# Will this change to a Trainium2 kernel pass its check?

The kernel runs 3 model parts in a row (pe, gru, lumina) on the 8 cores of one Trainium2 chip. It is written with Tile and Bass and kept as a source tree under src/, which a build step joins into one file. The check builds it, runs it in the instruction-level simulator with the race detector on, and compares the outputs with a reference. The source before the change passes.

## The change

~~~diff
--- a/src/common/softmax.py
+++ b/src/common/softmax.py
@@ -1,10 +1,12 @@
 from src.common.names import ACT, AXIS, P
 class Pass:
     def __init__(self, banks):
-        self.banks, self.count, self.written, self.read = banks, 0, {}, {}
+        self.banks, self.count, self.written, self.read, self.before = banks, 0, {}, {}, None
     def take(self, k):
         u = self.count
         self.count += 1
+        if u == 0 and self.before:
+            k.pe.after(*self.before)
         if u >= len(self.banks):
             k.pe.after(*self.read[u - len(self.banks)])
         return u, self.banks[u % len(self.banks)]
--- a/src/pe/attention.py
+++ b/src/pe/attention.py
@@ -63,18 +63,23 @@
     if h == 1:
         k.pool.after(k.dve, s.divided[job])
         k.x.scatter(f"mix{j}", sb.pe_mixall[:, :, own : own + each], sb.pe_mix[:, :, own : own + each])
-def begin(k, p):
+def begin(k, p, n):
     s = State()
     s.maxes = [call for job in JOBS for call in max_units(k, s, job)]
-    p.turns[1, 0].hold(k.pe)
+    for t in (0, 1):
+        p.turns[t, 1].hold(k.pe)
+    p.turns[0, 0].hold(k.pe)
     k.pe.after(k.pool, p.blank)
-    for which in range(2):
-        k.pe.after(k.act, p.raw[2, which])
+    k.pe.after(k.act, n.copied[TILES - 1])
+    early, s.max_ring = s.max_ring, softmax.Pass(BANKS_MAX[:1])
     for _ in range(4):
         s.maxes.pop(0)()
+    early.before, s.max_ring = s.max_ring.read[3], early
     return s
 def run(k, p, s):
     p.turns[2, 1].hold(k.pe)
+    for which in range(2):
+        k.pe.after(k.act, p.raw[2, which])
     tables.use(k, tables.ATTENTION)
     maxes = s.maxes
     units = [unit for job in JOBS for unit in units_of(job)]
--- a/src/pe/first.py
+++ b/src/pe/first.py
@@ -1,56 +1,105 @@
 from src.common import banks, rope, tables
 from src.pe import attention, norm, project
 from src.pe.config import CHUNKS, TILES, by_block
-PRODUCTS = {5: 0, 9: 1, 11: 2}
-ANGLES = {6: 0, 8: 1, 10: 2}
-ROTATE = {9: 0, 11: 1, 13: 2}
-IDLE = {2: 10, 3: 3, 4: 3, 5: 3, 10: 2}
+IDLE = {0: 10, 1: 3, 2: 3, 3: 3}
 def blank(k):
     nc, sb = k.nc, k.sb
     k.pool.chain(nc.gpsimd.memset(sb.pe_va[:, :, 64:192], 1.0))
     k.pool.chain(nc.gpsimd.memset(sb.pe_qa[64:128, :, :], 0.0))
     return k.pool.chain(nc.gpsimd.memset(sb.pe_ka[64:128, :, :], 1.0))
+class First:
+    def __init__(self, k, loads):
+        self.k, self.loads, self.n, self.p = k, loads, norm.Norm(), project.Chunks()
+        self.angles, self.marks, self.tables = rope.Tables(k.sb.pe_angx, project.BANK_SPARE), {}, {}
+    def stats(self, *tiles):
+        for t in tiles:
+            norm.stats(self.k, self.n, t, self.loads.x[t])
+            norm.rows(self.k, self.n, t)
+    def scale(self, t):
+        norm.scale(self.k, self.n, t)
+    def turn(self, t):
+        norm.turn(self.k, self.n, t, banks.of("tile"), project.BANK_SPARE, IDLE.get(t, 0))
+    def fold(self):
+        self.scaled, self.bias = project.fold(self.k, self.loads.qkv, self.loads.early)
+    def ready(self, i):
+        self.k.pe.after(self.k.act, self.n.copied[min(4 * i + 3, TILES - 1)])
+        self.k.pe.after(self.k.dve, self.scaled)
+    def product(self, i, which):
+        project.product(self.k, self.p, i, CHUNKS[i], which)
+    def value_product(self, i):
+        self.marks[i] = project.value_product(self.k, self.p, i, CHUNKS[i])
+    def values(self, i):
+        project.values(self.k, self.p, i, CHUNKS[i], self.marks[i], self.bias)
+    def spread(self, i):
+        sb, c = self.k.sb, CHUNKS[i]
+        self.loads.angles.done(self.k.pool)
+        self.make = self.angles.spread(self.k, [(sb.pe_angn[:, a, c[0] : c[0] + c[1]], by_block(out, c)) for a, out in enumerate((sb.pe_cosT, sb.pe_sinT))])
+    def table(self, i):
+        self.tables[i] = self.make()
+    def rotate(self, i, which, bank=None):
+        project.turn(self.k, self.p, i, CHUNKS[i], self.tables[i], which, bank)
 def run(k, loads):
-    sb = k.sb
-    n, p, marks = norm.Norm(), project.Chunks(), {}
-    angles = rope.Tables(sb.pe_angx, project.BANK_SPARE)
+    f = First(k, loads)
+    f.p.blank = blank(k)
     tables.use(k, tables.GATES)
     loads.consts.done(k.pe)
-    for t in range(TILES + 4):
-        if t < TILES:
-            norm.stats(k, n, t, loads.x[t])
-            norm.rows(k, n, t)
-        if 0 <= t - 1 < TILES:
-            norm.scale(k, n, t - 1)
-        if 0 <= t - 2 < TILES:
-            k.pe.after(k.act, angles.copied)
-            norm.turn(k, n, t - 2, banks.of("tile"), project.BANK_SPARE, IDLE.get(t, 0))
-        if t == 4:
-            scaled, bias = project.fold(k, loads.qkv, loads.early)
-        i = ANGLES.get(t)
-        if i is not None:
-            loads.angles.done(k.pool)
-            c = CHUNKS[i]
-            angles.add(k, [(sb.pe_angn[:, a, c[0] : c[0] + c[1]], by_block(out, c)) for a, out in enumerate((sb.pe_cosT, sb.pe_sinT))])
-        i = ROTATE.get(t)
-        if i is not None:
-            project.turn(k, p, i, CHUNKS[i], angles.copied, 1)
-            if i < 2:
-                project.turn(k, p, i, CHUNKS[i], angles.copied, 0)
-                project.values(k, p, i, CHUNKS[i], marks[i][2], bias)
-        i = PRODUCTS.get(t)
-        if i is not None:
-            marks[i] = project.products(k, p, i, CHUNKS[i], [(k.act, n.copied[t - 2]), (k.dve, scaled)])
-            project.raw(k, p, i, CHUNKS[i][3], marks[i])
-        if t == 8:
-            p.blank = blank(k)
-        if t == 12:
-            s = attention.begin(k, p)
-    k.norms, p.last, p.angles = n, marks[2][2], angles.copied
+    f.stats(0, 1)
+    for t in range(3):
+        f.scale(t)
+        f.turn(t)
+        f.stats(t + 2)
+    f.scale(3)
+    f.fold()
+    f.turn(3)
+    f.stats(5)
+    f.scale(4)
+    f.ready(0)
+    f.product(0, 1)
+    f.turn(4)
+    f.product(0, 0)
+    f.stats(6)
+    f.scale(5)
+    f.turn(5)
+    f.value_product(0)
+    f.stats(7)
+    f.scale(6)
+    f.turn(6)
+    f.spread(0)
+    f.stats(8)
+    f.scale(7)
+    f.turn(7)
+    f.table(0)
+    f.stats(9)
+    f.spread(1)
+    f.scale(8)
+    f.ready(1)
+    f.product(1, 1)
+    f.turn(8)
+    f.scale(9)
+    f.product(1, 0)
+    f.rotate(0, 1)
+    f.turn(9)
+    f.rotate(0, 0)
+    f.value_product(1)
+    f.values(0)
+    f.table(1)
+    f.spread(2)
+    f.rotate(1, 1)
+    f.ready(2)
+    f.product(2, 1)
+    s = attention.begin(k, f.p, f.n)
+    f.product(2, 0)
+    f.table(2)
+    f.rotate(1, 0)
+    f.values(1)
+    f.value_product(2)
+    f.rotate(2, 1)
+    p = f.p
+    k.norms, p.last, p.angles = f.n, f.marks[2], f.tables[2]
     def rest():
         k.pe.after(k.act, k.act.n)
-        project.turn(k, p, 2, CHUNKS[2], angles.copied, 0, project.BANK_SPARE)
-        project.values(k, p, 2, CHUNKS[2], marks[2][2], bias)
+        f.rotate(2, 0, project.BANK_SPARE)
+        f.values(2)
     p.rest = rest
     return p, s
 
--- a/src/pe/plan.py
+++ b/src/pe/plan.py
@@ -11,7 +11,7 @@
     ("pe_x", X_TILES, (P, 10, 1024), BF, "start", "qkv"),
     ("pe_hT", A0, (P, 8, 1280), BF, "start", "qkv"),
     ("pe_hn", W_DN + 32768, (P, 4, 1024), BF, "start", "qkv"),
-    ("pe_qb", A0 + 24576, (P, 2, 512), BF, "start", "qkv"),
+    ("pe_qb", A0 + 20736, (P, 2, 2, 512), BF, "start", "qkv"),
     ("pe_t1", A0 + 26624, (P, 2, 512), BF, "start", "qkv"),
     ("pe_t2", W_DN + 40960, (P, 2, 512), BF, "start", "qkv"),
     ("pe_cvb", A0 + 28672, (P, P), F32, "start", "qkv"),
--- a/src/pe/project.py
+++ b/src/pe/project.py
@@ -29,41 +29,34 @@
 class Chunks:
     def __init__(self):
         self.raw, self.turns, self.values = {}, {}, {}
-def products(k, s, i, chunk, ready):
+def product(k, s, i, chunk, which):
     nc, sb = k.nc, k.sb
     _, _, t0, n, _, _ = chunk
-    for line, mark in ready:
-        k.pe.after(line, mark)
-    marks = {}
-    for which, bank in ((1, BANK_K), (0, BANK_Q)):
-        ps = sb.bank(bank)[:, 0:n]
-        k.pe.after(k.act, s.raw.get((i - 1, which)))
-        for c in range(KC):
-            inst = nc.tensor.matmul(ps, lhsT=sb.w_qkv[:, which, c], rhs=sb.pe_hT[:, c, t0 : t0 + n], start=(c == 0), stop=(c == KC - 1))
-        marks[which] = k.pe.mark(inst)
+    ps = sb.bank((BANK_Q, BANK_K)[which])[:, 0:n]
+    k.pe.after(k.act, s.raw.get((i - 1, which)))
+    for c in range(KC):
+        inst = nc.tensor.matmul(ps, lhsT=sb.w_qkv[:, which, c], rhs=sb.pe_hT[:, c, t0 : t0 + n], start=(c == 0), stop=(c == KC - 1))
+    k.act.after(k.pe, k.pe.mark(inst))
+    before = s.turns.get((i - 2, which))
+    k.act.after(k.dve, before.raw if before else None)
+    s.raw[i, which] = k.act.mark(nc.scalar.activation(out=sb.pe_qb[:, i % 2, which, 0:n], in_=ps, func=ACT.Identity, bias=sb.v_cqk[:, which : which + 1], scale=1.0))
+def value_product(k, s, i, chunk):
+    nc, sb = k.nc, k.sb
+    _, _, t0, n, _, _ = chunk
     ps = sb.bank(BANK_V)[:, 0:n]
     k.pe.after(k.dve, s.values.get(i - 1))
     for t in range(n // P):
         for c in range(KC):
             at = t0 + t * P
             inst = nc.tensor.matmul(ps[:, t * P : (t + 1) * P], lhsT=sb.pe_hT[:, c, at : at + P], rhs=sb.w_qkv[:, 2, c], start=(c == 0), stop=(c == KC - 1))
-    marks[2] = k.pe.mark(inst)
-    return marks
-def raw(k, s, i, n, marks):
-    for which, bank in ((1, BANK_K), (0, BANK_Q)):
-        k.act.after(k.pe, marks[which])
-        before = s.turns.get((i - 1, which))
-        k.act.after(k.dve, before.raw if before else None)
-        s.raw[i, which] = k.act.mark(
-            k.nc.scalar.activation(out=k.sb.pe_qb[:, which, 0:n], in_=k.sb.bank(bank)[:, 0:n], func=ACT.Identity, bias=k.sb.v_cqk[:, which : which + 1], scale=1.0)
-        )
+    return k.pe.mark(inst)
 def turn(k, s, i, chunk, tables, which, bank=None):
     sb = k.sb
     _, _, t0, n, _, _ = chunk
     cols, dst = slice(t0, t0 + n), (sb.pe_qa, sb.pe_ka)[which]
     k.dve.after(k.act, tables)
     before, t1, t2 = s.turns.get((i - 1, which)), sb.pe_t1[:, which, 0:n], sb.pe_t2[:, which, 0:n]
-    mark = rope.products(k, sb.pe_qb[:, which, 0:n], (k.act, s.raw[i, which]), sb.pe_cosT[:, cols], sb.pe_sinT[:, cols], t1, t2, before.turned if before else None)
+    mark = rope.products(k, sb.pe_qb[:, i % 2, which, 0:n], (k.act, s.raw[i, which]), sb.pe_cosT[:, cols], sb.pe_sinT[:, cols], t1, t2, before.turned if before else None)
     if before:
         before.hold(k.pe)
     outs = [(slice(0, 64), dst[0:64, 0, cols], k.act), (slice(64, 128), dst[0:64, 1, cols], k.act)]
~~~

## Review

The change replaces the loop in src/pe/first.py by an explicit order, doubles the buffer pe_qb at a new offset, and adds a before mark to softmax.Pass. Which files does src/ contain, and where would the placements and rope helpers lie?

~~~text
$ wc -l src/*
     1 src/NAME
   206 src/build.py
    34 src/common/arena.py
    62 src/common/banks.py
    35 src/common/consts.py
    26 src/common/exchange.py
    29 src/common/lines.py
     7 src/common/names.py
    65 src/common/norm.py
    22 src/common/results.py
    52 src/common/rope.py
    12 src/common/sections.py
    52 src/common/softmax.py
     1 src/common/stages.py
    30 src/common/stream.py
     6 src/common/tables.py
    57 src/common/vectors.py
     4 src/common/warm.py
     5 src/gru/config.py
    48 src/gru/layer.py
    18 src/gru/load.py
    43 src/gru/output.py
    25 src/gru/plan.py
    49 src/gru/state.py
    85 src/gru/steps.py
    47 src/lumina/attention.py
    11 src/lumina/config.py
    51 src/lumina/enter.py
    51 src/lumina/fold.py
    20 src/lumina/layer.py
    25 src/lumina/load.py
    55 src/lumina/mlp.py
    44 src/lumina/mod.py
    43 src/lumina/output.py
    77 src/lumina/plan.py
    70 src/lumina/project.py
    29 src/lumina/reduce.py
    36 src/main.py
   101 src/pe/attention.py
    11 src/pe/config.py
    55 src/pe/first.py
    67 src/pe/layer.py
    32 src/pe/load.py
    64 src/pe/mlp.py
    42 src/pe/norm.py
    48 src/pe/output.py
    45 src/pe/plan.py
    81 src/pe/project.py
    62 src/schedule.py
  2141 total
~~~

The list shows src/common/rope.py, src/common/arena.py and src/pe/plan.py among the files. How does src/common/rope.py order its tables, and does it already hold a method spread for src/pe/first.py to call?

~~~text
$ cat -n src/common/rope.py | sed -n '1,52p'
1	from src.common.names import P
2	class Tables:
3	    def __init__(self, wide, bank):
4	        self.wide, self.bank, self.turned, self.copied = wide, bank, 0, 0
5	    def add(self, k, jobs):
6	        self.spread(k, jobs)()
7	    def spread(self, k, jobs):
8	        nc, sb = k.nc, k.sb
9	        k.pool.after(k.pe, self.turned)
10	        for i, (angles, _) in enumerate(jobs):
11	            n = angles.shape[1]
12	            for h in range(2):
13	                src = angles.unsqueeze(3).broadcast_to([P, n, 32, 2])
14	                spread = k.pool.mark(nc.gpsimd.tensor_copy(self.wide[:, 4 * i : 4 * i + n, h], src))
15	        return lambda: self.turn(k, jobs, spread)
16	    def turn(self, k, jobs, spread):
17	        nc, sb = k.nc, k.sb
18	        k.pe.after(k.pool, spread)
19	        k.pe.after(k.act, self.copied)
20	        ps = sb.bank_bf(self.bank)
21	        for i, (angles, _) in enumerate(jobs):
22	            for t in range(angles.shape[1]):
23	                src = self.wide[:, 4 * i + t].rearrange("p h i two -> p (h i two)")
24	                inst = nc.tensor.transpose(ps[:, (4 * i + t) * P : (4 * i + t + 1) * P], src, sb.k_ident[:, :])
25	        self.turned = k.pe.mark(inst)
26	        k.act.after(k.pe, self.turned)
27	        for i, (angles, out) in enumerate(jobs):
28	            cols = ps[:, 4 * i * P : (4 * i + angles.shape[1]) * P]
29	            self.copied = k.act.mark(nc.scalar.copy(out, cols.rearrange("p (t c b) -> p t c b", c=8, b=16)))
30	        return self.copied
31	class Turn:
32	    def __init__(self, raw, turned, read):
33	        self.raw, self.turned, self.read = raw, turned, read
34	    def hold(self, line):
35	        for pair in self.read:
36	            line.after(*pair)
37	def products(k, raw, raw_mark, cos, sin, t1, t2, free):
38	    k.dve.after(*raw_mark)
39	    k.dve.after(k.pe, free)
40	    k.nc.vector.tensor_mul(t1, raw, cos)
41	    return k.dve.mark(k.nc.vector.tensor_mul(t2, raw, sin))
42	def add(k, mark, bank, n, t1, t2, outs):
43	    nc, sb = k.nc, k.sb
44	    ps = sb.bank(bank)[:, 0:n]
45	    k.pe.after(k.dve, mark)
46	    nc.tensor.matmul(ps, lhsT=sb.k_ident[:, :], rhs=t1, start=True, stop=False)
47	    turned = k.pe.mark(nc.tensor.matmul(ps, lhsT=sb.k_turn[:, :], rhs=t2, start=False, stop=True))
48	    read = []
49	    for rows, dst, line in outs:
50	        line.after(k.pe, turned)
51	        read.append((line, line.mark((nc.scalar.copy if line is k.act else nc.vector.tensor_copy)(dst, ps[rows]))))
52	    return Turn(mark, turned, read)
~~~

The file list alone did not show placements. Which tensors lie in src/pe/plan.py near offset A0 + 20736, and over which stages is each of them live?

~~~text
$ cat -n src/pe/plan.py | sed -n '1,45p'
1	from src.common.names import BF, F32, P
2	W_QKV, W_O, W_UP, W_DN, A0 = 4096, 10240, 26624, 92160, 157696
3	X_TILES = W_DN + 45056
4	DN_HEAD = 16
5	ROWS = (
6	    ("w_qkv", W_QKV, (P, 3, 8, P), BF, "start", "qkv"),
7	    ("w_o", W_O, (P, 8, 1024), BF, "start", "wo"),
8	    ("w_up", W_UP, (P, 8, 8, 512), BF, "start", "up"),
9	    ("w_dn", W_DN, (P, DN_HEAD, 1024), BF, "start", "down"),
10	    ("w_dn_tail", W_DN + DN_HEAD * 2048, (P, 32 - DN_HEAD, 1024), BF, "att", "down"),
11	    ("pe_x", X_TILES, (P, 10, 1024), BF, "start", "qkv"),
12	    ("pe_hT", A0, (P, 8, 1280), BF, "start", "qkv"),
13	    ("pe_hn", W_DN + 32768, (P, 4, 1024), BF, "start", "qkv"),
14	    ("pe_qb", A0 + 24576, (P, 2, 512), BF, "start", "qkv"),
15	    ("pe_t1", A0 + 26624, (P, 2, 512), BF, "start", "qkv"),
16	    ("pe_t2", W_DN + 40960, (P, 2, 512), BF, "start", "qkv"),
17	    ("pe_cvb", A0 + 28672, (P, P), F32, "start", "qkv"),
18	    ("pe_qa", A0 + 29184, (P, 2, 1280), BF, "start", "att"),
19	    ("pe_ka", A0 + 34304, (P, 2, 1280), BF, "start", "att"),
20	    ("pe_va", A0 + 39424, (P, 10, 256), BF, "start", "att"),
21	    ("pe_cosT", A0 + 44544, (P, 1280), BF, "start", "qkv"),
22	    ("pe_sinT", A0 + 47104, (P, 1280), BF, "start", "qkv"),
23	    ("pe_mixall", A0 + 49664, (P, 8, 160), BF, "start", "wo"),
24	    ("v_bqkv", A0 + 53504, (1, 3, P), BF, "start", "qkv"),
25	    ("pe_angn", A0 + 52224, (P, 2, 10, 32), BF, "start", "qkv"),
26	    ("pe_angx", W_DN + 43008, (P, 8, 2, 32, 2), BF, "start", "qkv"),
27	    ("pe_PT0", A0, (P, 10, 512), BF, "att", "att"),
28	    ("pe_PT1", A0 + 10240, (P, 10, 512), BF, "att", "att"),
29	    ("pe_m2", A0 + 20480, (P, 2, 4, 2), F32, "att", "att"),
30	    ("pe_m1", A0 + 20608, (P, 2, 4), BF, "att", "att"),
31	    ("pe_ln", A0 + 20672, (P, 512), F32, "att", "att"),
32	    ("pe_rl", A0 + 22720, (P, 512), F32, "att", "att"),
33	    ("pe_mix", A0 + 24768, (P, 8, 160), BF, "att", "wo"),
34	    ("pe_xo", A0 + 44544, (P, 2, 1024), BF, "att", "att"),
35	    ("pe_xT", A0 + 52224, (P, 8, 160), BF, "att", "wo"),
36	    ("pe_x2", A0, (P, 8, 160), F32, "wo", "down"),
37	    ("pe_x2b", A0 + 5120, (P, 8, 160), BF, "wo", "wo"),
38	    ("pe_c", A0 + 7680, (P, 8, 160), F32, "wo", "wo"),
39	    ("pe_sq", A0 + 12800, (P, 8, 160), BF, "wo", "wo"),
40	    ("pe_h2", A0 + 15360, (P, 8, 160), BF, "wo", "up"),
41	    ("pe_rstd", A0 + 17920, (P, 2, 160), F32, "wo", "wo"),
42	    ("pe_hid", A0 + 29184, (P, 32, 160), BF, "up", "down"),
43	    ("pe_y0", A0 + 19200, (P, 8, 160), BF, "down", "l_att"),
44	    ("pe_y0n", A0 + 21760, (P, 2, 1024), BF, "down", "l_qkv"),
45	)
~~~

The file list alone did not show the projection code. What are the banks BANK_Q, BANK_K, BANK_V and BANK_SPARE, and how do turn and values in src/pe/project.py wait?

~~~text
$ cat -n src/pe/project.py | sed -n '1,80p'
1	from src.common import banks, rope
2	from src.common.names import ACT, ALU, P
3	from src.pe.config import KC
4	BANK_Q, BANK_K, BANKS_TURN, BANK_V, BANK_SPARE = (banks.of(n) for n in ("q", "k", "pair", "v", "spare"))
5	def fold(k, weights, early):
6	    nc, sb = k.nc, k.sb
7	    weights.done(k.pe)
8	    early.done(k.pe)
9	    ps, pv = sb.bank(BANK_Q), sb.bank(BANK_K)[:, 0:P]
10	    for i in range(2):
11	        for c in range(KC):
12	            nc.tensor.matmul(ps[:, i : i + 1], lhsT=sb.w_qkv[:, i, c], rhs=sb.v_ba[:, c : c + 1], start=(c == 0), stop=False)
13	        inst = nc.tensor.matmul(ps[:, i : i + 1], lhsT=sb.v_bqkv[:, i], rhs=sb.k_ones[0:1, 0:1], start=False, stop=True)
14	    qk = k.pe.mark(inst)
15	    for c in range(KC):
16	        nc.tensor.matmul(pv, lhsT=sb.v_ba[:, c : c + 1].broadcast_to([P, P]), rhs=sb.w_qkv[:, 2, c], start=(c == 0), stop=False)
17	    v = k.pe.mark(nc.tensor.matmul(pv, lhsT=sb.k_ones[0:1, :], rhs=sb.v_bqkv[:, 2], start=False, stop=True))
18	    early.done(k.dve)
19	    gains = k.dve.mark(nc.vector.tensor_copy(sb.v_gaf[:, :], sb.v_ga[:, :]))
20	    k.dve.after(k.pe, qk)
21	    nc.vector.tensor_copy(sb.v_cqk[:, :], ps[:, 0:2])
22	    k.act.after(k.pe, v)
23	    bias = k.act.mark(nc.scalar.copy(sb.pe_cvb[:, :], pv))
24	    k.dve.after(k.pe, v)
25	    k.dve.after(k.dve, gains)
26	    for c in range(KC):
27	        inst = nc.vector.tensor_scalar_mul(sb.w_qkv[:, :, c], sb.w_qkv[:, :, c], sb.v_gaf[:, c : c + 1])
28	    return k.dve.mark(inst), bias
29	class Chunks:
30	    def __init__(self):
31	        self.raw, self.turns, self.values = {}, {}, {}
32	def products(k, s, i, chunk, ready):
33	    nc, sb = k.nc, k.sb
34	    _, _, t0, n, _, _ = chunk
35	    for line, mark in ready:
36	        k.pe.after(line, mark)
37	    marks = {}
38	    for which, bank in ((1, BANK_K), (0, BANK_Q)):
39	        ps = sb.bank(bank)[:, 0:n]
40	        k.pe.after(k.act, s.raw.get((i - 1, which)))
41	        for c in range(KC):
42	            inst = nc.tensor.matmul(ps, lhsT=sb.w_qkv[:, which, c], rhs=sb.pe_hT[:, c, t0 : t0 + n], start=(c == 0), stop=(c == KC - 1))
43	        marks[which] = k.pe.mark(inst)
44	    ps = sb.bank(BANK_V)[:, 0:n]
45	    k.pe.after(k.dve, s.values.get(i - 1))
46	    for t in range(n // P):
47	        for c in range(KC):
48	            at = t0 + t * P
49	            inst = nc.tensor.matmul(ps[:, t * P : (t + 1) * P], lhsT=sb.pe_hT[:, c, at : at + P], rhs=sb.w_qkv[:, 2, c], start=(c == 0), stop=(c == KC - 1))
50	    marks[2] = k.pe.mark(inst)
51	    return marks
52	def raw(k, s, i, n, marks):
53	    for which, bank in ((1, BANK_K), (0, BANK_Q)):
54	        k.act.after(k.pe, marks[which])
55	        before = s.turns.get((i - 1, which))
56	        k.act.after(k.dve, before.raw if before else None)
57	        s.raw[i, which] = k.act.mark(
58	            k.nc.scalar.activation(out=k.sb.pe_qb[:, which, 0:n], in_=k.sb.bank(bank)[:, 0:n], func=ACT.Identity, bias=k.sb.v_cqk[:, which : which + 1], scale=1.0)
59	        )
60	def turn(k, s, i, chunk, tables, which, bank=None):
61	    sb = k.sb
62	    _, _, t0, n, _, _ = chunk
63	    cols, dst = slice(t0, t0 + n), (sb.pe_qa, sb.pe_ka)[which]
64	    k.dve.after(k.act, tables)
65	    before, t1, t2 = s.turns.get((i - 1, which)), sb.pe_t1[:, which, 0:n], sb.pe_t2[:, which, 0:n]
66	    mark = rope.products(k, sb.pe_qb[:, which, 0:n], (k.act, s.raw[i, which]), sb.pe_cosT[:, cols], sb.pe_sinT[:, cols], t1, t2, before.turned if before else None)
67	    if before:
68	        before.hold(k.pe)
69	    outs = [(slice(0, 64), dst[0:64, 0, cols], k.act), (slice(64, 128), dst[0:64, 1, cols], k.act)]
70	    s.turns[i, which] = rope.add(k, mark, BANKS_TURN[which] if bank is None else bank, n, t1, t2, outs)
71	def values(k, s, i, chunk, mark, bias):
72	    nc, sb = k.nc, k.sb
73	    _, _, t0, n, _, _ = chunk
74	    ps = sb.bank(BANK_V)[:, 0:n].rearrange("p (t f) -> p t f", f=P)
75	    a, tiles = t0 // P, n // P
76	    k.dve.after(k.pe, mark)
77	    k.dve.after(k.act, bias)
78	    for h, at in ((0, 0), (1, 192)):
79	        add = sb.pe_cvb[:, 64 * h : 64 * h + 64].unsqueeze(1).broadcast_to([P, tiles, 64])
80	        inst = nc.vector.tensor_tensor(out=sb.pe_va[:, a : a + tiles, at : at + 64], in0=ps[:, :, 64 * h : 64 * h + 64], in1=add, op=ALU.add)
~~~

The file list alone did not show the attention code. What does begin in src/pe/attention.py wait for before its four max units, and which banks do these units take?

~~~text
$ cat -n src/pe/attention.py | sed -n '1,80p'
1	from src.common import banks, softmax, tables
2	from src.common.names import AXIS, P
3	from src.pe.config import CHUNKS, SCALE, TILES
4	PIECES = ((0, 640), (640, 640))
5	BANKS_MAX, BANKS_SCORE, BANKS_OUT = banks.of("max")[::2], banks.of("score"), banks.of("out")
6	JOBS = [(j, h) for j in range(len(CHUNKS)) for h in range(2)]
7	LEAD = 1
8	LATER = (1, 3)
9	class State:
10	    def __init__(self):
11	        self.max_ring, self.score_ring = softmax.Pass(BANKS_MAX), softmax.Pass(BANKS_SCORE)
12	        self.rows, self.scored, self.weighed, self.inverse, self.divided = {}, {}, {}, {}, {}
13	def max_units(k, s, job):
14	    sb, nc = k.sb, k.nc
15	    j, h = job
16	    _, _, t0, n, _, _ = CHUNKS[j]
17	    tiles = n // P
18	    def unit(t, i):
19	        k0, width = PIECES[i]
20	        softmax.max_unit(k, s.max_ring, sb.pe_qa[:, h, t0 + t * P : t0 + (t + 1) * P], sb.pe_ka[:, h], k0, width, sb.pe_m2[:, h, t, i : i + 1])
21	    def finish():
22	        m = sb.pe_m1[:, h, 0:tiles]
23	        k.dve.after(*s.max_ring.read[s.max_ring.count - 1])
24	        mark = k.dve.mark(nc.vector.reduce_max(out=m, in_=sb.pe_m2[:, h, 0:tiles], axis=AXIS.X))
25	        s.rows[job] = softmax.max_rows(k, m, mark, tiles, s.max_ring, sb.pe_qa[64:65, h, t0 : t0 + n], k.dve)
26	    return [lambda t=t, i=i: unit(t, i) for i in range(2) for t in range(tiles)] + [finish]
27	def units_of(job):
28	    tiles = 512 // CHUNKS[job[0]][3]
29	    return [(job, t, tiles) for t in range(0, TILES, tiles)]
30	def score(k, s, job, t, tiles):
31	    sb, (j, h) = k.sb, job
32	    _, _, t0, n, _, _ = CHUNKS[j]
33	    probs = (sb.pe_PT0, sb.pe_PT1)[h]
34	    if t == 0:
35	        k.pe.after(k.dve, s.rows[job])
36	    free = (k.pe, s.weighed.get((j - 1, h, t + tiles - 1)))
37	    keys = [sb.pe_ka[:, h, u * P : (u + 1) * P] for u in range(t, t + tiles)]
38	    s.scored[job, t] = softmax.score_unit(k, s.score_ring, sb.pe_qa[:, h, t0 : t0 + n], keys, n, SCALE, probs[:, t : t + tiles, 0:n], free)
39	def value(k, s, job, t, tiles):
40	    sb, (j, h) = k.sb, job
41	    n = CHUNKS[j][3]
42	    probs = (sb.pe_PT0, sb.pe_PT1)[h]
43	    if t == 0:
44	        k.pe.after(k.dve, s.divided.get((j - 1, h)))
45	    for u in range(t, t + tiles):
46	        s.weighed[j, h, u] = softmax.value_unit(k, sb.bank(BANKS_OUT[h])[:, 0:n], sb.pe_va[:, u, h * P : h * P + P], probs[:, u, 0:n], s.scored[job, t], u == 0, u == TILES - 1)
47	def invert(k, s, job):
48	    sb, (j, h) = k.sb, job
49	    n = CHUNKS[j][3]
50	    mine, sums = softmax.halves(h == 1)
51	    k.act.after(k.pe, s.weighed[j, h, TILES - 1])
52	    k.act.after(k.dve, s.divided.get((j - 1, h)))
53	    k.act.chain(softmax.log(k, sb.pe_ln[mine, 0:n], sb.bank(BANKS_OUT[h])[sums, 0:n]))
54	    s.inverse[job] = k.act.mark(softmax.inverse(k, sb.pe_rl[mine, 0:n], sb.pe_ln[mine, 0:n]))
55	def divide(k, s, job):
56	    sb, (j, h) = k.sb, job
57	    _, _, _, n, each, own = CHUNKS[j]
58	    mine = softmax.halves(h == 1)[0]
59	    src = sb.bank(BANKS_OUT[h])[mine, 0:n].rearrange("p (c w) -> p c w", w=each)
60	    rec = sb.pe_rl[mine, 0:n].rearrange("p (c w) -> p c w", w=each)
61	    k.dve.after(k.act, s.inverse[job])
62	    s.divided[job] = k.dve.mark(k.nc.vector.tensor_mul(sb.pe_mix[mine, :, own : own + each], src, rec))
63	    if h == 1:
64	        k.pool.after(k.dve, s.divided[job])
65	        k.x.scatter(f"mix{j}", sb.pe_mixall[:, :, own : own + each], sb.pe_mix[:, :, own : own + each])
66	def begin(k, p):
67	    s = State()
68	    s.maxes = [call for job in JOBS for call in max_units(k, s, job)]
69	    p.turns[1, 0].hold(k.pe)
70	    k.pe.after(k.pool, p.blank)
71	    for which in range(2):
72	        k.pe.after(k.act, p.raw[2, which])
73	    for _ in range(4):
74	        s.maxes.pop(0)()
75	    return s
76	def run(k, p, s):
77	    p.turns[2, 1].hold(k.pe)
78	    tables.use(k, tables.ATTENTION)
79	    maxes = s.maxes
80	    units = [unit for job in JOBS for unit in units_of(job)]
~~~

Line 5 of src/pe/attention.py takes every second bank of max, and pe_qb at A0 + 20736 covers 4096 bytes to 24832, meeting pe_ln, pe_rl and the first bytes of pe_mix. Which bank numbers do the names max, q, k, pair, v, spare and tile carry?

~~~text
$ cat -n src/common/banks.py | sed -n '1,62p'
1	from src.common.stages import STAGES
2	ROWS = (
3	    ("tile", (0, 1), "start", "qkv", ()),
4	    ("q", (2,), "start", "qkv", ()),
5	    ("k", (3,), "start", "qkv", ()),
6	    ("pair", (4, 5), "start", "qkv", ()),
7	    ("v", (6,), "start", "qkv", ()),
8	    ("spare", (7,), "start", "qkv", ()),
9	    ("max", (0, 1, 2, 3), "qkv", "att", ("tile", "q", "k")),
10	    ("score", (4, 5), "att", "att", ()),
11	    ("out", (6, 7), "att", "att", ()),
12	    ("own", (2, 3), "wo", "wo", ()),
13	    ("wo", (0, 1, 2, 3), "wo", "wo", ("own",)),
14	    ("norm", (4, 5), "wo", "wo", ()),
15	    ("mod", (7,), "wo", "up", ()),
16	    ("warm_wo", (6,), "wo", "wo", ()),
17	    ("up", (0, 1, 2, 3, 6, 7, 4, 5), "up", "up", ("mod",)),
18	    ("down", (0, 1, 2, 3), "down", "down", ()),
19	    ("rows0", (4, 7), "gru_out", "gru_out", ()),
20	    ("gate_rx", (0, 1), "gru", "gru", ()),
21	    ("gate_z", (2, 3), "gru", "gru", ()),
22	    ("gate_h", (4,), "gru", "gru", ()),
23	    ("state", (5, 6), "down", "gru", ()),
24	    ("warm_gru", (7,), "gru", "gru", ()),
25	    ("shift", (7, 3), "gru", "gru", ("gate_z", "warm_gru")),
26	    ("angles", (1,), "gru", "gru", ("gate_rx",)),
27	    ("late", (1, 3), "gru", "gru_out", ("gate_rx", "gate_z", "shift", "angles")),
28	    ("norm_x", (0, 2), "gru_out", "l_in", ()),
29	    ("rows1_late", (5,), "gru_out", "l_in", ()),
30	    ("warm_in", (3,), "l_in", "l_in", ()),
31	    ("pack", (0, 1, 2), "l_qkv", "l_qkv", ()),
32	    ("mean", (3, 4, 5), "l_qkv", "l_qkv", ()),
33	    ("l_v", (6, 7), "l_qkv", "l_qkv", ()),
34	    ("l_score", (0, 1, 2), "l_att", "l_att", ()),
35	    ("l_max", (3, 4, 5), "l_att", "l_att", ()),
36	    ("l_out", (3, 4, 5), "l_att", "l_att", ("l_max",)),
37	    ("l_row", (6, 7), "l_att", "l_att", ()),
38	    ("warm_att", (7,), "l_att", "l_att", ("l_row",)),
39	    ("early", (7,), "l_att", "l_att", ("l_row", "warm_att")),
40	    ("part", (0, 1, 2, 6), "l_wo", "l_wo", ()),
41	    ("sum", (7, 0), "l_wo", "l_wo", ("part",)),
42	    ("rows1_early", (2,), "l_wo", "l_wo", ("part",)),
43	    ("l_norm", (3, 4), "l_wo", "l_wo", ()),
44	    ("warm_wo2", (5,), "l_wo", "l_wo", ()),
45	    ("gate", (0, 2), "l_ff", "l_ff", ()),
46	    ("gated", (1, 6), "l_ff", "l_ff", ()),
47	    ("part2", (3, 4, 5, 7), "l_down", "l_down", ()),
48	    ("sum2", (0, 6), "l_down", "l_down", ()),
49	    ("rows2", (1, 2), "l_down", "l_down", ()),
50	)
51	def checked(rows):
52	    stage, table = STAGES.index, {}
53	    for i, (name, banks, first, last, _) in enumerate(rows):
54	        for other, others, a, b, _ in rows[:i]:
55	            meet = stage(first) <= stage(b) and stage(a) <= stage(last) and set(banks) & set(others)
56	            assert not meet or other in rows[i][4], (other, name)
57	        table[name] = banks
58	    return table
59	TABLE = checked(ROWS)
60	def of(name):
61	    banks = TABLE[name]
62	    return banks[0] if len(banks) == 1 else banks
~~~

Lines 66 to 75 of src/pe/attention.py showed the waits of begin before its four max units: the query turn of chunk 1, blank, and two raw marks. How do max_unit, take and max_rows in src/common/softmax.py record and use the reads of a bank?

~~~text
$ cat -n src/common/softmax.py | sed -n '1,52p'
1	from src.common.names import ACT, AXIS, P
2	class Pass:
3	    def __init__(self, banks):
4	        self.banks, self.count, self.written, self.read = banks, 0, {}, {}
5	    def take(self, k):
6	        u = self.count
7	        self.count += 1
8	        if u >= len(self.banks):
9	            k.pe.after(*self.read[u - len(self.banks)])
10	        return u, self.banks[u % len(self.banks)]
11	def max_unit(k, ring, q, keys, k0, n, out):
12	    nc = k.nc
13	    u, bank = ring.take(k)
14	    ps = k.sb.bank(bank, 2)
15	    for at in range(0, n, 512):
16	        m = min(512, n - at)
17	        inst = nc.tensor.matmul(ps[:, at : at + m], lhsT=q, rhs=keys[:, k0 + at : k0 + at + m], start=True, stop=True)
18	    ring.written[u] = k.pe.mark(inst)
19	    k.dve.after(k.pe, ring.written[u])
20	    ring.read[u] = (k.dve, k.dve.mark(nc.vector.reduce_max(out=out, in_=ps[:, 0:n], axis=AXIS.X)))
21	def max_rows(k, m, mark, count, ring, q_row, copier):
22	    nc = k.nc
23	    u, bank = ring.take(k)
24	    ps = k.sb.bank(bank)[64:65, 0 : count * P]
25	    k.pe.after(k.dve, mark)
26	    for i in range(count):
27	        inst = nc.tensor.matmul(ps[:, i * P : (i + 1) * P], lhsT=m[:, i : i + 1], rhs=k.sb.k_minus[:, :], start=True, stop=True)
28	    ring.written[u] = k.pe.mark(inst)
29	    copier.after(k.pe, ring.written[u])
30	    copy = nc.scalar.copy if copier is k.act else nc.vector.tensor_copy
31	    ring.read[u] = (copier, copier.mark(copy(q_row, ps)))
32	    return ring.read[u][1]
33	def score_unit(k, ring, q, keys, n, scale, probs, probs_free):
34	    nc = k.nc
35	    u, bank = ring.take(k)
36	    ps = k.sb.bank(bank)[:, 0 : len(keys) * n].rearrange("p (t n) -> p t n", n=n)
37	    for t, tile in enumerate(keys):
38	        inst = nc.tensor.matmul(ps[:, t], lhsT=tile, rhs=q, start=True, stop=True)
39	    ring.written[u] = k.pe.mark(inst)
40	    k.act.after(k.pe, ring.written[u])
41	    k.act.after(*probs_free)
42	    ring.read[u] = (k.act, k.act.mark(nc.scalar.activation(out=probs, in_=ps, func=ACT.Exp, scale=scale)))
43	    return ring.read[u][1]
44	def value_unit(k, out, values, probs, probs_mark, first, last):
45	    k.pe.after(k.act, probs_mark)
46	    return k.pe.mark(k.nc.tensor.matmul(out, lhsT=values, rhs=probs, start=first, stop=last))
47	def halves(odd):
48	    return (slice(64, 128), slice(0, 64)) if odd else (slice(0, 64), slice(64, 128))
49	def log(k, out, sums):
50	    return k.nc.scalar.activation(out=out, in_=sums, func=ACT.Ln)
51	def inverse(k, out, logs):
52	    return k.nc.scalar.activation(out=out, in_=logs, func=ACT.Exp, scale=-1.0)
~~~

The lines of src/common/rope.py showed that spread already exists and returns a closure. In which order did the old loop in src/pe/first.py place the products, turns and tables?

~~~text
$ cat -n src/pe/first.py | sed -n '1,55p'
1	from src.common import banks, rope, tables
2	from src.pe import attention, norm, project
3	from src.pe.config import CHUNKS, TILES, by_block
4	PRODUCTS = {5: 0, 9: 1, 11: 2}
5	ANGLES = {6: 0, 8: 1, 10: 2}
6	ROTATE = {9: 0, 11: 1, 13: 2}
7	IDLE = {2: 10, 3: 3, 4: 3, 5: 3, 10: 2}
8	def blank(k):
9	    nc, sb = k.nc, k.sb
10	    k.pool.chain(nc.gpsimd.memset(sb.pe_va[:, :, 64:192], 1.0))
11	    k.pool.chain(nc.gpsimd.memset(sb.pe_qa[64:128, :, :], 0.0))
12	    return k.pool.chain(nc.gpsimd.memset(sb.pe_ka[64:128, :, :], 1.0))
13	def run(k, loads):
14	    sb = k.sb
15	    n, p, marks = norm.Norm(), project.Chunks(), {}
16	    angles = rope.Tables(sb.pe_angx, project.BANK_SPARE)
17	    tables.use(k, tables.GATES)
18	    loads.consts.done(k.pe)
19	    for t in range(TILES + 4):
20	        if t < TILES:
21	            norm.stats(k, n, t, loads.x[t])
22	            norm.rows(k, n, t)
23	        if 0 <= t - 1 < TILES:
24	            norm.scale(k, n, t - 1)
25	        if 0 <= t - 2 < TILES:
26	            k.pe.after(k.act, angles.copied)
27	            norm.turn(k, n, t - 2, banks.of("tile"), project.BANK_SPARE, IDLE.get(t, 0))
28	        if t == 4:
29	            scaled, bias = project.fold(k, loads.qkv, loads.early)
30	        i = ANGLES.get(t)
31	        if i is not None:
32	            loads.angles.done(k.pool)
33	            c = CHUNKS[i]
34	            angles.add(k, [(sb.pe_angn[:, a, c[0] : c[0] + c[1]], by_block(out, c)) for a, out in enumerate((sb.pe_cosT, sb.pe_sinT))])
35	        i = ROTATE.get(t)
36	        if i is not None:
37	            project.turn(k, p, i, CHUNKS[i], angles.copied, 1)
38	            if i < 2:
39	                project.turn(k, p, i, CHUNKS[i], angles.copied, 0)
40	                project.values(k, p, i, CHUNKS[i], marks[i][2], bias)
41	        i = PRODUCTS.get(t)
42	        if i is not None:
43	            marks[i] = project.products(k, p, i, CHUNKS[i], [(k.act, n.copied[t - 2]), (k.dve, scaled)])
44	            project.raw(k, p, i, CHUNKS[i][3], marks[i])
45	        if t == 8:
46	            p.blank = blank(k)
47	        if t == 12:
48	            s = attention.begin(k, p)
49	    k.norms, p.last, p.angles = n, marks[2][2], angles.copied
50	    def rest():
51	        k.pe.after(k.act, k.act.n)
52	        project.turn(k, p, 2, CHUNKS[2], angles.copied, 0, project.BANK_SPARE)
53	        project.values(k, p, 2, CHUNKS[2], marks[2][2], bias)
54	    p.rest = rest
55	    return p, s
~~~

The marks and waits go through objects named pe, act, dve and pool whose class was not yet shown. How do after, mark and chain in src/common/lines.py count and wait?

~~~text
$ cat -n src/common/lines.py | sed -n '1,29p'
1	class Line:
2	    def __init__(self, tc, engine, name):
3	        self.e, self.name = engine, name
4	        self.sem = tc.alloc_semaphore(f"line_{name}")
5	        self.n = 0
6	        self.seen = {}
7	    def mark(self, inst):
8	        inst.then_inc(self.sem, 1)
9	        self.n += 1
10	        return self.n
11	    def chain(self, inst):
12	        value = self.mark(inst)
13	        self.after(self, value)
14	        return value
15	    def after(self, line, value):
16	        if value and self.seen.get(line.name, 0) < value:
17	            self.e.wait_ge(line.sem, value)
18	            self.seen[line.name] = value
19	class Batch:
20	    def __init__(self, tc, name):
21	        self.name, self.sem, self.n = name, tc.alloc_semaphore(f"batch_{name}"), 0
22	    def load(self, engine, out, in_):
23	        engine.dma_start(out=out, in_=in_).then_inc(self.sem, 16)
24	        self.n += 16
25	        return self
26	    def done(self, line):
27	        if line.seen.get(self.name, 0) < self.n:
28	            line.e.wait_ge(self.sem, self.n)
29	            line.seen[self.name] = self.n
~~~

Line 45 of src/pe/project.py takes its wait from s.values.get(i - 1), and the new order puts value_product(1) before values(0). The hazards named are bank v overwritten unread, pe_qb bytes under pe_ln, and banks 2 to 5 at begin and run. The lines read so far tie bank v to one number in src/common/banks.py, line 7. Which lines in src/ name BANK_V, values, p.last, p.angles or the removed products and raw, so that another wait for the values mark would show?

~~~text
$ grep -rnE 'BANK_V|\.values|p\.last|p\.angles|project\.(products|raw)|p\.blank|p\.raw|\.rest\b' src
src/pe/first.py:40:                project.values(k, p, i, CHUNKS[i], marks[i][2], bias)
src/pe/first.py:43:            marks[i] = project.products(k, p, i, CHUNKS[i], [(k.act, n.copied[t - 2]), (k.dve, scaled)])
src/pe/first.py:44:            project.raw(k, p, i, CHUNKS[i][3], marks[i])
src/pe/first.py:46:            p.blank = blank(k)
src/pe/first.py:49:    k.norms, p.last, p.angles = n, marks[2][2], angles.copied
src/pe/first.py:53:        project.values(k, p, 2, CHUNKS[2], marks[2][2], bias)
src/pe/first.py:54:    p.rest = rest
src/pe/project.py:4:BANK_Q, BANK_K, BANKS_TURN, BANK_V, BANK_SPARE = (banks.of(n) for n in ("q", "k", "pair", "v", "spare"))
src/pe/project.py:31:        self.raw, self.turns, self.values = {}, {}, {}
src/pe/project.py:44:    ps = sb.bank(BANK_V)[:, 0:n]
src/pe/project.py:45:    k.pe.after(k.dve, s.values.get(i - 1))
src/pe/project.py:74:    ps = sb.bank(BANK_V)[:, 0:n].rearrange("p (t f) -> p t f", f=P)
src/pe/project.py:81:    s.values[i] = k.dve.mark(inst)
src/pe/attention.py:70:    k.pe.after(k.pool, p.blank)
src/pe/attention.py:72:        k.pe.after(k.act, p.raw[2, which])
src/pe/attention.py:84:    p.rest()
src/pe/attention.py:94:            k.pe.after(k.dve, p.values[2] if t + tiles > 8 else None)
src/build.py:68:        self.imports = list(dict.fromkeys([m for m, _, _ in self.names.values()] + list(self.modules.values())))
src/build.py:170:    for m in LOADED.values():
~~~

What does src/schedule.py wrap pe.run in?

~~~text
$ cat -n src/schedule.py | sed -n '1,62p'
1	from concourse import mybir
2	from src.common import banks, tables
3	from src.common.results import Rows
4	from src.common.sections import passage
5	from src.common.warm import warm
6	from src.gru import layer as gru
7	from src.gru.output import rows as rows_of
8	from src.lumina import enter, fold, plan, project
9	from src.lumina import layer as lumina
10	from src.lumina import mlp as mlp_of_lumina
11	from src.pe import layer as pe
12	from src.pe import mlp
13	def run(k):
14	    with k.tc.manual_schedule(engines={mybir.EngineType.SP}):
15	        stages(k)
16	def stages(k):
17	    sb = k.sb
18	    y0, y1, y2 = Rows(k, "y0", 160, 1024), Rows(k, "y1", 96, 768), Rows(k, "y2", 32, 1536)
19	    with passage(k, "trunk", plan.trunk_use(sb.rows), (), (y0, y1)):
20	        y, entry, angles = pe.run(k)
21	        angles.spread(k)
22	        ones, folded, y0_rows = enter.blank(k), fold.Fold(k), mlp.RowsOf(k, y)
23	        g, late = gru.run(k, entry, lambda: lumina.prefetch_late(k), folded, angles.make)
24	        x, free = enter.norm_and_send(k, g, late, lambda: y0_rows.turn(range(4)))
25	        folded.scale()
26	        folded.weights()
27	        last = rows_of(k, sb.l_xT[:, :, :], (k.dve, x), banks.of("rows1_late"), sb.g_y1[:, 1], k.act)
28	        y0_rows.turn(range(4, 8))
29	        wide, narrow = y0_rows.copy()
30	        for line, mark in free:
31	            k.pe.after(line, mark)
32	        project.seed(k, folded, (0,))
33	        k.pe.after(k.act, narrow)
34	        project.seed(k, folded, (1,))
35	        warm(k, banks.of("warm_in"), 5)
36	        enter.blank_rows(k)
37	        k.x.arrived(k.pool, "nall")
38	        y0.send(k, 0, 128, sb.pe_y0n[:, 0], (k.act, wide))
39	        y0.send(k, 128, 32, sb.pe_y0n[0:32, 1], (k.act, narrow))
40	        y1.send(k, 64, 32, sb.g_y1[0:32, 1], (k.act, last))
41	        turns, v = project.run(k, folded, angles.mark, ones)
42	    early = gru.Early(k, g)
43	    with passage(k, "heads", plan.HEADS_USE):
44	        lumina.weigh_heads(k, turns, v, early)
45	    def send_early():
46	        mark = early.rows()
47	        k.x.arrived(k.pool, "att1")
48	        y1.send(k, 0, 64, sb.g_y1[0:64, 0], mark)
49	    with passage(k, "middle", plan.MIDDLE_USE, (y0, y1)):
50	        x2 = lumina.middle(k, x, send_early)
51	        for out in (y0, y1):
52	            out.arrived(k, k.sp)
53	        k.x.arrived(k.sp, "h2b")
54	        warm(k, banks.of("warm_wo2"), 12)
55	        tables.use(k, tables.SILU)
56	    y0.store(k, k.outs[0], 10)
57	    y1.store(k, k.outs[1], 6)
58	    with passage(k, "tail", plan.TAIL_USE, (y2,)):
59	        mlp_of_lumina.run(k, x2, lambda cols, ready: y2.send(k, 0, 32, sb.l_yn[:, cols], ready, cols=cols))
60	        k.x.departed(k.pool, k.x.sent)
61	        y2.arrived(k, k.sp)
62	    y2.store(k, k.outs[2], 2)
~~~

Lines 14 and 19 of src/schedule.py wrap pe.run in manual_schedule and a passage. Does src/common/sections.py make this one critical section, in which only explicit waits order the engines?

~~~text
$ cat -n src/common/sections.py | sed -n '1,12p'
1	from contextlib import contextmanager
2	@contextmanager
3	def passage(k, name, uses, rows=(), sends=()):
4	    fin = k.tc.alloc_semaphore(f"fin_{name}")
5	    lines = (k.pe, k.act, k.dve, k.pool)
6	    done = {(fin, len(lines)): [*k.sb.whole(uses), *(r.buf[:, :, :] for r in sends)]}
7	    done |= {(r.got, 1): [r.buf[:, :, :]] for r in rows}
8	    with k.tc.tile_critical(name=name, done=done):
9	        yield
10	        for line in lines:
11	            line.after(line, line.n)
12	            line.e.nop().then_inc(fin, 1)
~~~

Does bank 6 in the changed kernel raise a race?

## Verdict

1. The change unrolls src/pe/first.py, splits products into product and value_product, doubles pe_qb, and starts the maxima earlier on one bank pair.
2. pe_qb now covers A0 + 20736 to 24832, clear of pe_hT, pe_m2, pe_m1 and pe_t1. It meets pe_ln and pe_rl, but invert waits on PE's weighed mark (src/pe/attention.py 51), and PE waited for the rotation products (src/common/rope.py 45). This overlap is closed. Slot reuse by chunk 2 waits for turns of chunk 0, set earlier. The slot reuse is closed too.
3. Banks 2 and 3: the raw waits move to run, before ring unit 1 uses bank 2; unit 0 waits for before. Banks 4 and 5: turns[2, 1].hold waits for a later ACT mark than turns[1, 0]. These banks are closed.
4. Bank 6 (BANK_V, one bank, src/common/banks.py 7): the old loop called values(0) at t = 9 before products(1), so src/pe/project.py line 45 waited for s.values[0]. The new order calls value_product(1) before values(0); s.values.get(0) is None and Line.after skips it. PE's last wait on DVE there is the rotation mark of rotate(0, 0), emitted before values(0). PE overwrites bank 6 while DVE reads it, unordered. This should fire.
5. src/common/sections.py uses tile_critical, so the explicit waits likely are the whole order: data race.

Forecast: data race.

## The check

~~~text
tile_stack_pe_gru_lumina.py: 47 modules, 2032 lines
E   concourse.bass_interp.WorkerRaceCondition: Worker process crashed during simulation: 1 (exit code 1), 2 (exit code 1), 3 (exit code 1), 4 (exit code 1), 5 (exit code 1), 6 (exit code 1), 7 (exit code 1), 8 (exit code 1)
E   Worker 1 raised bass_rust.PsumBankConflict: PSUM bank conflict (core 0): PE WRITE(psum_banks) and the earlier DVE READ(psum_banks) both use PSUM bank 6, partitions 0-31, and nothing orders them: the earlier instruction is DVE instruction #56 and engine PE is only synchronized with DVE instructions through #54. Two engines may not access one 2048-byte PSUM bank within the same 32-partition quadrant at the same time, reads included and whether or not their bytes overlap (here partitions 0-127 on DVE and 0-127 on PE): the bank is one single-ported RAM per partition and the hardware does not arbitrate. On trn2 the NEFF runs to completion and NRT reports TRAINIUM_NC_ERROR_TYPE_PSUM_COLLISION (NRT_EXEC_COMPLETED_WITH_ERR, code 1004), a colliding read can return corrupted data and a colliding Activation or DVE write is mostly dropped; measured for every pairing of a PE write, an Activation read or write and a DVE read or write in one block, clean across quadrants and across banks. Order the two with a semaphore wait, or put them on different banks. (neuron-cc's scheduler fences such pai
E   Prior Instruction I-753 : DVE TensorTensor out=[dt.bfloat16@timed_kernel/pe_va_131_set+192:[[2560, 128], [256, 4], [1, 64]]] in=[dt.float32@psum_banks_set+3136:[[4096, 128], [128, 4], [1, 64]], dt.float32@timed_kernel/pe_cvb_128_set+64:[[128, 128], [0, 4], [1, 64]]] op=AluOpType.add  update:S[line_dve]++1 layer=timed_kernel
E   Current Instruction I-719 :  PE Matmult out=[dt.float32@psum_banks_set+3072:[[4096, 128], [1, 128]]] in=[dt.bfloat16@timed_kernel/w_qkv_117_set+2048:[[3072, 128], [1, 128]], dt.bfloat16@timed_kernel/pe_hT_123_set+512:[[10240, 128], [1, 128]]] start_tensor_calc=True stop_tensor_calc=False tile_size=(128, 128) tile_position=(0, 0)  layer=timed_kernel
E   Prior READ AP: PhysicalAccessPattern(ap=[[4096, 128], [128, 4], [1, 64]], offset=3136, dtype=dt.float32, dynamic_ap_info=None, memref='psum_banks', memsetref='psum_banks_set', shape_register=None, bass_ap=None)
E   Current WRITE AP: PhysicalAccessPattern(ap=[[4096, 128], [1, 128]], offset=3072, dtype=dt.float32, dynamic_ap_info=None, memref='psum_banks', memsetref='psum_banks_set', shape_register=None, bass_ap=None)
E   Prior Instruction Traceback:
E     File "test_sim_stack_pe_gru_lumina.py", line 1161, in test_tile_stack_pe_gru_lumina
E       _rtest()
E     File "test_sim_stack_pe_gru_lumina.py", line 867, in test_tile_stack_pe_gru_lumina
E       _ret = tile_stack_pe_gru_lumina_kernel(tc, ins, outs)
E     File "src/main.py:36, in tile_stack_pe_gru_lumina_kernel
E       schedule__run(k)
E     File "src/schedule.py:15, in schedule__run
E       schedule__stages(k)
E     File "src/schedule.py:20, in schedule__stages
E       y, entry, angles = pe_layer__run(k)
E     File "src/pe/layer.py:31, in pe_layer__run
E       projected, s = pe_first__run(k, loads)
E     File "src/pe/first.py:84, in pe_first__run
E       f.values(0)
E     File "src/pe/first.py:32, in values
E       pe_project__values(self.k, self.p, i, pe_config__CHUNKS[i], self.marks[i], self.bias)
E     File "src/pe/project.py:73, in pe_project__values
E       inst = nc.vector.tensor_tensor(out=sb.pe_va[:, a : a + tiles, at : at + 64], in0=ps[:, :, 64 * h : 64 * h + 64], in1=add, op=common_names__ALU.add)
E   Current Instruction Traceback:
E     File "test_sim_stack_pe_gru_lumina.py", line 1161, in test_tile_stack_pe_gru_lumina
E       _rtest()
E     File "test_sim_stack_pe_gru_lumina.py", line 867, in test_tile_stack_pe_gru_lumina
E       _ret = tile_stack_pe_gru_lumina_kernel(tc, ins, outs)
E     File "src/main.py:36, in tile_stack_pe_gru_lumina_kernel
E       schedule__run(k)
E     File "src/schedule.py:15, in schedule__run
E       schedule__stages(k)
E     File "src/schedule.py:20, in schedule__stages
E       y, entry, angles = pe_layer__run(k)
E     File "src/pe/layer.py:31, in pe_layer__run
E       projected, s = pe_first__run(k, loads)
E     File "src/pe/first.py:83, in pe_first__run
E       f.value_product(1)
...
E       self.marks[i] = pe_project__value_product(self.k, self.p, i, pe_config__CHUNKS[i])
E     File "src/pe/project.py:51, in pe_project__value_product
E       inst = nc.tensor.matmul(ps[:, t * common_names__P : (t + 1) * common_names__P], lhsT=sb.pe_hT[:, c, at : at + common_names__P], rhs=sb.w_qkv[:, 2, c], start=(c == 0), stop=(c == pe_config__KC - 1))
E   (The other workers' errors are in this exception's `raised`, and on stderr.)
1 failed
~~~

## Finding the cause

The output answers yes: PsumBankConflict names PE writing bank 6 from src/pe/first.py line 83 against the DVE read from line 84, in the order forecast. This patch swaps the two lines, so s.values[0] is set when value_product(1) asks for it. Does the check then pass?

The message names bank 6: DVE instruction 56, the TensorTensor of values(0) (src/pe/first.py line 84), reads it while the PE Matmult of value_product(1) (line 83) writes it, and PE is synchronized with DVE through 54. BANK_V is one bank for every chunk. value_product asks k.pe.after(k.dve, s.values.get(i - 1)); for i = 1 this returned None, since values(0), which stores s.values[0], was emitted one line later, and Line.after skips a None. PE therefore overwrote chunk 0's value sums without waiting for DVE's read of them in values(0). The old loop called values(0) at t = 9 before products for chunk 1, so the wait was emitted. The change's new line order in run set it off.

~~~diff
--- a/src/pe/first.py
+++ b/src/pe/first.py
@@ -80,8 +80,8 @@
     f.rotate(0, 1)
     f.turn(9)
     f.rotate(0, 0)
+    f.values(0)
     f.value_product(1)
-    f.values(0)
     f.table(1)
     f.spread(2)
     f.rotate(1, 1)
~~~

With values(0) emitted first, value_product(1) waits on PE for DVE's values mark before it writes bank 6. The later pair, values(1) then value_product(2), already stands in that order. The conflict should be gone and the check likely passes.

~~~text
tile_stack_pe_gru_lumina.py: 47 modules, 2032 lines
Relative error of output 0 in the simulator: 2.944e-03
Relative error of output 1 in the simulator: 4.073e-03
Relative error of output 2 in the simulator: 4.554e-03
1 passed
~~~

The fix was run again with one part left out at a time (lines of the changed kernel):
- src/pe/first.py:83: needed; without it: E   concourse.bass_interp.WorkerFailure: Worker process crashed during simulation: 1 (exit code 1), 2 (exit code 1), 3 (exit code 1), 4 (exit code 1), 5 (exit code 1), 6 (exit code 1), 7 (exit code 1)
- src/pe/first.py:84: needed; without it: E   concourse.bass_interp.WorkerRaceCondition: Worker process crashed during simulation: 1 (exit code 1), 2 (exit code 1), 3 (exit code 1), 4 (exit code 1), 5 (exit code 1), 6 (exit code 1), 7 (exit c

## Why

In the changed src/pe/first.py, value_product(1) was emitted one line before values(0). In src/pe/project.py, value_product takes its wait from s.values.get(i - 1), and values(0) stores s.values[0]. The lookup therefore returned None, Line.after in src/common/lines.py emitted no wait, and nothing ordered PE's write to PSUM bank 6 with DVE's read of chunk 0's sums there. The check raised PsumBankConflict on bank 6, with PE synchronized with DVE through #54 and the read at #56. Swapping those two lines alone made the check pass.

To carry away: for chunks 1 and 2, the source before the change and the version that passed emitted values(i - 1) before the V product of chunk i, so the lookup returned a mark; where value_product(1) came first, it returned None and the check failed.

Read before the verdict: src/common/rope.py:1-52, src/pe/plan.py:1-45, src/pe/project.py:1-80, src/pe/attention.py:1-80, src/common/banks.py:1-62, src/common/softmax.py:1-52, src/pe/first.py:1-55, src/common/lines.py:1-29, src/schedule.py:1-62, src/common/sections.py:1-12.
